# Will this change to a Trainium2 kernel pass its check?

The kernel runs 3 model parts in a row (swinl, fnetl, tinyllama) on the 8 cores of one Trainium2 chip. It is written with Tile and Bass and kept as a source tree under src/, which a build step joins into one file. The check builds it, runs it in the instruction-level simulator with the race detector on, and compares the outputs with a reference. The source before the change passes.

## The change

~~~diff
--- a/src/common/kernel.py
+++ b/src/common/kernel.py
@@ -26,9 +26,10 @@
         for sem, n in self.sent:
             self.pool.wait((sem, n))
         self.pool.mark(self.nc.gpsimd.memset(self.t["tiny"][:, 2:3], 0.0))
-        for name in early:
+        early = dict(early)
+        for name in list(early):
             for other in self.arena.aliases(name):
-                early = {**early, other: early[name]}
+                early.setdefault(other, early[name])
         rest = [t[:] for n, t in self.t.items() if n not in early]
         for lane in (self.pe, self.act, self.dve, self.pool):
             done[lane.sem, lane.n] = list(rest)
--- a/src/common/stream.py
+++ b/src/common/stream.py
@@ -1,4 +1,4 @@
-RING = 8
+RING = 4
 PIECE = 2048
 class Stream:
     def __init__(self, k):
--- a/src/schedule.py
+++ b/src/schedule.py
@@ -47,14 +47,14 @@
     k.stream.until("w_o", k.at["hT5"])
     fnetl_loads.small(k)
     tiny_loads.small(k)
-    k.stream.until("w_dn1")
+    k.stream.until("cos_d0")
     consts.windows(k)
     k.exchange.send("x_got", t["x_got"][:], t["xw"][:], k.at["x0"], k.at["x1"], rearrange="R (S b) h f -> S (R b) h f")
     fnetl_loads.tables(k)
     k.at["y0_zero"] = k.pool.mark(nc.gpsimd.memset(t["y0"][:], 0.0))
     attention.run(k)
     nc.scalar.preload_act_table(ACT.Gelu_apprx_tanh)
-    k.stream.until("cos_d1", k.at["mix2"])
+    k.stream.until("sin_d0", k.at["mix2"])
     oproj.begin(k)
     mix.transpose(k, 0, 7)
     oproj.add(k, 0)
@@ -74,6 +74,7 @@
     consts.pairs(k)
     fnetl_loads.bias_row(k, k.at["x1_1"])
     ln_mid.send(k, "d", k.at["h2cg"])
+    k.stream.until("w_up2_0", k.at["h2cg"])
     tables.transpose(k)
     warm(k, 14, 7, hot)
     mlp.up(k, "c", (4, 5, 6))
@@ -83,13 +84,13 @@
     mlp.up(k, "d", (6, 7))
     k.dve.wait(k.at["y0_zero"])
     mlp.finish(k, "c", 0, ((64, 128),))
-    ln_mid.send(k, "e")
-    k.stream.until("w_dn2", k.at["y0c1"])
+    k.stream.until("w_up30", k.at["y0c1"])
     fourier.residual(k)
     mlp.down(k, "d", (6, 2), (k.act, k.act))
     warm(k, 6, 5, hot)
     fourier.positions(k, 0, 5, k.dve)
     fourier.positions(k, 1, 6, k.act)
+    ln_mid.send(k, "e", k.at["xg1"])
     for i in range(2):
         mlp.send(k, "d", i)
     fourier.channels(k)
@@ -97,12 +98,12 @@
     mlp.up(k, "e", (6, 7, 0))
     mlp.down(k, "e", (6, 0, 2), (k.act, k.act))
     first_norm.send(k, 2, 1)
-    k.stream.until("w_up30", k.at["x1b"])
+    k.stream.until("w_gate2", k.at["x1b"])
     rows.transpose(k, 2, "x1g2", (2, 3))
     first_norm.send(k, 0, 2, k.at["x1g2_1"])
     mlp2.up(k, 2, 3, (0, 1, 6, 5))
     mlp2.down(k, 2, 2, 4, (k.dve, k.act))
-    k.stream.until("w_up31", k.at["part2_2"])
+    k.stream.until("w_up33", k.at["part2_2"])
     for a in range(2):
         rows.transpose(k, a, "x1g0", (2, 3))
     mlp2.up(k, 0, 2, (6, 7))
@@ -111,7 +112,6 @@
     mlp2.add_parts(k, (2,), (0, 1))
     k.at["y1c_own"] = mlp2.second_norm(k, t["y1c"][:], 1)
     rows.send(k, "y1c", t["y1g"], t["y1c"], 2, 1, k.at["y1c_own"])
-    k.stream.until("w_up33", k.at["y1c_own"])
     for a in range(2):
         mlp2.down(k, a, 0, (6, 2)[a], (k.act, k.act))
         mlp2.send(k, a, k.at["y1c_1"])
~~~

## Review

The diff halves RING in src/common/stream.py to 4 and moves several stream.until marks in src/schedule.py. How does class Stream use RING, PIECE and its until arguments to place pieces and order loads?

~~~text
$ cat -n src/common/stream.py | sed -n '1,60p'
1	RING = 8
2	PIECE = 2048
3	class Stream:
4	    def __init__(self, k):
5	        self.k, self.n, self.queue = k, 0, []
6	        self.ring = [k.tc.alloc_semaphore(f"load_{i}") for i in range(RING)]
7	    def add(self, loads):
8	        for name, dst, src in loads:
9	            rows = dst.shape[1] if len(dst.shape) == 3 else 1
10	            step = rows
11	            while step > 1 and 2 * step * dst.shape[-1] > PIECE:
12	                step = -(-step // 2)
13	            for lo in range(0, rows, step):
14	                hi = min(lo + step, rows)
15	                part = (dst, src) if rows == 1 else (dst[:, lo:hi, :], src[:, lo:hi, :])
16	                self.queue.append((name if hi == rows else None, *part))
17	    def until(self, last, *after):
18	        k = self.k
19	        k.sp.wait(*after)
20	        while True:
21	            name, dst, src = self.queue.pop(0)
22	            i, turn = self.n % RING, self.n // RING
23	            self.n += 1
24	            if turn:
25	                k.sp.wait((self.ring[i], 16 * turn))
26	            k.nc.sync.dma_start(out=dst, in_=src).then_inc(self.ring[i], 16)
27	            self.pieces = getattr(self, "pieces", []) + [(self.ring[i], 16 * (turn + 1))]
28	            if name:
29	                k.at[name], self.pieces = self.pieces, []
30	            if name == last:
31	                return
32	class Side:
33	    def __init__(self, k, lane, name):
34	        self.k, self.lane, self.name, self.n = k, lane, name, 0
35	    def load(self, parts, *after):
36	        sem = self.k.tc.alloc_semaphore(f"{self.name}_{self.n}")
37	        self.n += 1
38	        self.lane.wait(*after)
39	        for dst, src in parts:
40	            self.lane.e.dma_start(out=dst, in_=src).then_inc(sem, 16)
41	        return sem, 16 * len(parts)
~~~

Lines 19-27 answer it: a piece on a reused ring semaphore is issued after the preceding increment of 16 arrived, and until first makes sp wait on its after arguments. What order do the moved until marks take in schedule.py, against the calls around them?

~~~text
$ cat -n src/schedule.py | sed -n '1,80p'
1	from src.common import consts
2	from src.common.kernel import Kernel
3	from src.common.types import ACT
4	from src.common.warm import warm
5	from src.fnetl import first_norm, fourier
6	from src.fnetl import loads as fnetl_loads
7	from src.fnetl import mlp as mlp2
8	from src.fnetl import plan as plan2
9	from src.fnetl import rows, tables
10	from src.tinyllama import down, gate_up, inputs
11	from src.tinyllama import loads as tiny_loads
12	from src.tinyllama import plan as plan3
13	from src.swinl import attention, ln_in, ln_mid
14	from src.swinl import loads as swinl_loads
15	from src.swinl import mix, mlp, oproj, plan
16	def run(tc, ins, outs):
17	    k = Kernel(tc, ins)
18	    for p in (consts.PLAN, plan.PLAN, plan2.PLAN, plan3.PLAN):
19	        k.put(p)
20	    done = {}
21	    with tc.tile_critical(name="stack", done=done):
22	        body(k)
23	        arrived = {"y0ng": ("y0ng",), "xg": ("xg0", "xg1"), "y1g": ("y1c_0", "y1c_1", "y1r_0", "y1r_1"), "y2g": [f"y2g_{n}" for n in range(4)]}
24	        k.close(done, {t: [k.at[m] for m in marks] for t, marks in arrived.items()})
25	    y0, y1, y2 = outs
26	    tc.nc.sync.dma_start(out=y0[640:, :].rearrange("(g p) c -> p g c", p=128), in_=k.t["xg"][:])
27	    tc.nc.sync.dma_start(out=y0[:640, :].rearrange("(g p) c -> p g c", p=128), in_=k.t["y0ng"][:])
28	    tc.nc.sync.dma_start(out=y1.rearrange("(a p) c -> p a c", p=128), in_=k.t["y1g"][:])
29	    tc.nc.sync.dma_start(out=y2[:, :], in_=k.t["y2g"][32:, :])
30	def body(k):
31	    nc, t = k.nc, k.t
32	    for loads in (swinl_loads.stream(k), fnetl_loads.stream(k), tiny_loads.stream_gate_up(k), tiny_loads.stream_down(k)):
33	        k.stream.add(loads)
34	    swinl_loads.small(k)
35	    k.stream.until("w_v")
36	    nc.scalar.preload_act_table(ACT.Exp)
37	    consts.first(k)
38	    k.pe.wait(k.at["ident"])
39	    warm(k, 46, 7, t["ident"], 128)
40	    ln_in.normalize(k)
41	    ln_in.columns(k)
42	    warm(k, 8, 7, t["ident"], 128)
43	    consts.reversal(k)
44	    k.at["v_ones"] = k.pool.mark(nc.gpsimd.memset(t["v"][:, :, :, 32:33], 1.0))
45	    nc.gpsimd.remote_dma_hostgen_rebase()
46	    ln_in.transposed(k)
47	    k.stream.until("w_o", k.at["hT5"])
48	    fnetl_loads.small(k)
49	    tiny_loads.small(k)
50	    k.stream.until("w_dn1")
51	    consts.windows(k)
52	    k.exchange.send("x_got", t["x_got"][:], t["xw"][:], k.at["x0"], k.at["x1"], rearrange="R (S b) h f -> S (R b) h f")
53	    fnetl_loads.tables(k)
54	    k.at["y0_zero"] = k.pool.mark(nc.gpsimd.memset(t["y0"][:], 0.0))
55	    attention.run(k)
56	    nc.scalar.preload_act_table(ACT.Gelu_apprx_tanh)
57	    k.stream.until("cos_d1", k.at["mix2"])
58	    oproj.begin(k)
59	    mix.transpose(k, 0, 7)
60	    oproj.add(k, 0)
61	    mix.transpose(k, 1, 4)
62	    oproj.add(k, 1)
63	    mix.transpose(k, 2, 7)
64	    oproj.add(k, 2)
65	    ln_in.more_columns(k)
66	    tables.spread(k, (2, 3, 5, 6))
67	    k.pe.wait(k.at["w_up1"])
68	    hot = t["w_up1"][:].rearrange("p k c -> p (k c)")[:, :512]
69	    warm(k, 4, 7, hot)
70	    ln_mid.normalize(k)
71	    ln_mid.transposed(k)
72	    ln_mid.send(k, "c")
73	    k.stream.until("sin_d1", k.at["h2c"])
74	    consts.pairs(k)
75	    fnetl_loads.bias_row(k, k.at["x1_1"])
76	    ln_mid.send(k, "d", k.at["h2cg"])
77	    tables.transpose(k)
78	    warm(k, 14, 7, hot)
79	    mlp.up(k, "c", (4, 5, 6))
80	    mlp.down(k, "c", (0, 2, 4), (k.dve, k.act))
~~~

Line 50 holds until w_dn1, line 57 cos_d1 after mix2 and line 73 sin_d1 after h2c; the change puts cos_d0 at line 50, where no after is given. Which later marks and consumers stand in the remainder of body, lines 80 to 140?

~~~text
$ cat -n src/schedule.py | sed -n '80,140p'
80	    mlp.down(k, "c", (0, 2, 4), (k.dve, k.act))
81	    for i in range(3):
82	        mlp.send(k, "c", i)
83	    mlp.up(k, "d", (6, 7))
84	    k.dve.wait(k.at["y0_zero"])
85	    mlp.finish(k, "c", 0, ((64, 128),))
86	    ln_mid.send(k, "e")
87	    k.stream.until("w_dn2", k.at["y0c1"])
88	    fourier.residual(k)
89	    mlp.down(k, "d", (6, 2), (k.act, k.act))
90	    warm(k, 6, 5, hot)
91	    fourier.positions(k, 0, 5, k.dve)
92	    fourier.positions(k, 1, 6, k.act)
93	    for i in range(2):
94	        mlp.send(k, "d", i)
95	    fourier.channels(k)
96	    first_norm.run(k)
97	    mlp.up(k, "e", (6, 7, 0))
98	    mlp.down(k, "e", (6, 0, 2), (k.act, k.act))
99	    first_norm.send(k, 2, 1)
100	    k.stream.until("w_up30", k.at["x1b"])
101	    rows.transpose(k, 2, "x1g2", (2, 3))
102	    first_norm.send(k, 0, 2, k.at["x1g2_1"])
103	    mlp2.up(k, 2, 3, (0, 1, 6, 5))
104	    mlp2.down(k, 2, 2, 4, (k.dve, k.act))
105	    k.stream.until("w_up31", k.at["part2_2"])
106	    for a in range(2):
107	        rows.transpose(k, a, "x1g0", (2, 3))
108	    mlp2.up(k, 0, 2, (6, 7))
109	    for i in range(3):
110	        mlp.send(k, "e", i, k.at["red2_2"])
111	    mlp2.add_parts(k, (2,), (0, 1))
112	    k.at["y1c_own"] = mlp2.second_norm(k, t["y1c"][:], 1)
113	    rows.send(k, "y1c", t["y1g"], t["y1c"], 2, 1, k.at["y1c_own"])
114	    k.stream.until("w_up33", k.at["y1c_own"])
115	    for a in range(2):
116	        mlp2.down(k, a, 0, (6, 2)[a], (k.act, k.act))
117	        mlp2.send(k, a, k.at["y1c_1"])
118	    k.stream.until("w_dn3_3", k.at["y1c_1"], k.at["xT1_1"], *(k.at[f"red{b}_sent"] for b in ("c0", "c1", "c2", "d0", "d1")))
119	    inputs.gain(k)
120	    inputs.transposed(k)
121	    inputs.scale(k)
122	    gate_up.matmuls(k, 0, {3: lambda: mlp.finish(k, "d", 6, ((0, 32),), k.at["y0_read"]), 6: lambda: rest_rows(k)})
123	    gate_up.silu(k, 0)
124	    gate_up.matmuls(k, 1, {2: lambda: mlp2.add_parts(k, (0, 1), (6, 7)), 6: lambda: rest_norm(k), 9: lambda: gate_up.transpose(k, 0)})
125	    gate_up.silu(k, 1)
126	    down.first_half(k)
127	    gate_up.transpose(k, 1)
128	    down.second_half(k)
129	    down.finish(k)
130	def rest_rows(k):
131	    mlp.finish(k, "e", 6, ((32, 64), (64, 80)), k.at["y0_read"])
132	    mlp.send_rest(k, k.at["y0d1"], k.at["y0e1"])
133	def rest_norm(k):
134	    done = mlp2.second_norm(k, k.t["y1r"][:], 7)
135	    rows.send(k, "y1r", k.t["y1g"], k.t["y1r"], 0, 2, done)
~~~

The change loads up to cos_d0 at schedule.py line 50, and fnetl_loads.stream is queued second at line 32. In which order does src/fnetl/loads.py queue cos_d0, sin_d0, cos_d1, sin_d1 and the weights?

~~~text
$ cat -n src/fnetl/loads.py | sed -n '1,60p'
1	import concourse.bass as bass
2	from src.fnetl.config import NORM_ROWS
3	from src.swinl.loads import runs, tiled
4	def stream(k):
5	    t, ins, out = k.t, k.ins, []
6	    for name in ("cos_d", "sin_d"):
7	        for i in range(2):
8	            out.append((f"{name}{i}", t[name][:, 4 * i : 4 * i + 4, :], tiled(ins["fnetl_" + name])[:, 4 * i : 4 * i + 4, :]))
9	    for h in range(2):
10	        out.append((f"w_up2_{h}", t["w_up2"][:, 4 * h : 4 * h + 4, :], runs(ins["fnetl_w_m0up"][512 * h : 512 * h + 512, :])))
11	    return out + [("w_dn2", t["w_dn2"][:], runs(ins["fnetl_w_m0down"]))]
12	def tables(k):
13	    t, ins = k.t, k.ins
14	    pid = k.nc.gpsimd.partition_id()
15	    parts = []
16	    for j, name in enumerate(("cos_t", "sin_t")):
17	        for a in range(3):
18	            parts.append((t["t_rows"][16 * a : 16 * a + 16, j, :], ins["fnetl_" + name][bass.ds(pid * 16 + a * 128, 16), :]))
19	    k.at["t_rows"] = k.pool_side.load(parts)
20	def small(k):
21	    parts = [(k.t["rows2"][:, i, :], k.ins["fnetl_" + name][:].unsqueeze(0)) for i, name in enumerate(NORM_ROWS)]
22	    parts.append((k.t["b_up2b"][:], k.ins["fnetl_b_m0up"].rearrange("(p k) -> p k", p=128)))
23	    k.at["rows2"] = k.sp_side.load(parts)
24	def bias_row(k, *after):
25	    k.at["b_dn2"] = k.sp_side.load([(k.t["b_dn2"][:], k.ins["fnetl_b_m0down"][:].unsqueeze(0))], *after)
~~~

schedule.py lines 80-134 show the later marks; loads.py lines 6-11 queue cos_d0, cos_d1, sin_d0, sin_d1, w_up2_0, w_up2_1, w_dn2. The change loads cos_d0 without mix2 and sin_d0 after mix2. What does the plan module imported at schedule.py line 8 place for cos_d, sin_d, w_up2 and w_dn2, and over which tiles?

~~~text
$ cat -n src/fnetl/plan.py | sed -n '1,50p'
1	from src.common.types import BF16, F32
2	PLAN = [
3	    ("cos_d", "w_dft", 0, [128, 8, 1024], BF16),
4	    ("sin_d", "w_dft", 16384, [128, 8, 1024], BF16),
5	    ("w_up2", "w_mlp2", 0, [128, 8, 512], BF16),
6	    ("w_dn2", "w_mlp2", 8192, [128, 4, 1024], BF16),
7	    ("rows2", "w_mlp2", 0, [1, 4, 1024], BF16),
8	    ("t_rows", "w_mlp2", 8192, [48, 2, 384], BF16),
9	    ("g_a0", "x2", 12288, [128, 512], BF16),
10	    ("b_a0", "x2", 13312, [128, 512], BF16),
11	    ("g_b0", "x2", 14336, [128, 512], BF16),
12	    ("b_b0", "x2", 15360, [128, 512], BF16),
13	    ("y1r", "x2", 16384, [128, 512], BF16),
14	    ("b_up2b", "const", 5280, [128, 4], BF16),
15	    ("b_up2", "const", 5312, [128, 4], F32),
16	    ("st3", "const", 5344, [128, 6], F32),
17	    ("mv3", "const", 5376, [128, 8], F32),
18	    ("tT", "w_o", 0, [128, 3, 2, 64], BF16),
19	    ("pq", "w_o", 768, [128, 6, 2, 64], BF16),
20	    ("b_dn2", "w_o", 2304, [1, 1024], BF16),
21	    ("x1f", "w_o", 4352, [128, 512], F32),
22	    ("x1b", "w_o", 6400, [128, 512], BF16),
23	    ("y1c", "w_o", 7424, [128, 512], BF16),
24	    ("t1", "w_in", 19200, [128, 512], F32),
25	    ("x1g", "w_l3", 45056, [128, 3, 1024], BF16),
26	    ("xT", "w_dft", 0, [128, 8, 3, 128], BF16),
27	    ("hid2", "w_dft", 6144, [128, 4, 3, 128], BF16),
28	    ("part2", "w_dft", 9216, [128, 3, 1024], BF16),
29	    ("red2", "x1", 7680, [128, 3, 1024], BF16),
30	    ("y1g", "x1", 13824, [128, 3, 1024], BF16),
31	]
~~~

The imports at schedule.py line 15 give src/swinl/plan.py as the plan of the first model, whose tiles live while cos_d0 would now be loaded. Which tiles does it place, and at which offsets?

~~~text
$ cat -n src/swinl/plan.py | sed -n '1,70p'
1	from src.common.types import BF16, F32
2	PLAN = [
3	    ("w_q", "w_in", 0, [128, 6, 384], BF16),
4	    ("w_k", "w_in", 4608, [128, 6, 384], BF16),
5	    ("w_v", "w_in", 9216, [128, 6, 384], BF16),
6	    ("vtab", "w_in", 13824, [128, 3, 480], BF16),
7	    ("w_o", "w_o", 0, [128, 6, 768], BF16),
8	    ("w_up1", "w_mlp1", 0, [128, 6, 384], BF16),
9	    ("w_dn1", "w_mlp1", 4608, [128, 3, 768], BF16),
10	    ("colb", "const", 1152, [128, 48], BF16),
11	    ("rows", "const", 1248, [6, 128], BF16),
12	    ("cols", "const", 1504, [128, 60], F32),
13	    ("b_o", "const", 1760, [1, 768], BF16),
14	    ("b_dn1", "const", 3296, [1, 768], BF16),
15	    ("st1", "const", 4832, [128, 2, 12], F32),
16	    ("mv1", "const", 4928, [128, 2, 4], F32),
17	    ("mx", "const", 4960, [128, 6, 4], F32),
18	    ("rs", "const", 5056, [128, 3, 8], F32),
19	    ("st2", "const", 5152, [128, 12], F32),
20	    ("mv2", "const", 5216, [128, 4], F32),
21	    ("xw", "w_in", 16704, [128, 2, 768], BF16),
22	    ("p", "w_in", 19776, [128, 2, 4, 256], BF16),
23	    ("xn", "x1", 0, [128, 2, 768], BF16),
24	    ("hT", "x1", 3072, [128, 6, 256], BF16),
25	    ("qT", "x1", 6144, [128, 3, 256], BF16),
26	    ("kT", "x1", 7680, [128, 3, 256], BF16),
27	    ("v", "x1", 9216, [128, 2, 12, 33], BF16),
28	    ("pT", "x1", 10816, [128, 2, 8, 128], BF16),
29	    ("mix", "x1", 14912, [128, 3, 2, 128], BF16),
30	    ("mix_got", "x1", 17984, [128, 3, 2, 128], BF16),
31	    ("mixT", "x1", 19520, [128, 2, 3, 4, 32], BF16),
32	    ("x_got", "x1", 21056, [128, 2, 768], BF16),
33	    ("b_v", "x1", 24128, [1, 384], BF16),
34	    ("x1", "x2", 0, [128, 768], F32),
35	    ("xn2", "x2", 3072, [128, 768], BF16),
36	    ("y0", "x2", 4608, [128, 768], BF16),
37	    ("h2c", "x2", 6144, [128, 6, 48], BF16),
38	    ("h2d", "x2", 6720, [128, 6, 32], BF16),
39	    ("h2e", "x2", 7104, [128, 6, 48], BF16),
40	    ("h2cg", "w_l3", 45056, [128, 8, 6, 48], BF16),
41	    ("hidc", "w_l3", 49664, [128, 3, 3, 128], BF16),
42	    ("partc", "w_l3", 51968, [128, 3, 768], BF16),
43	    ("redc", "w_l3", 56576, [128, 3, 768], BF16),
44	    ("h2dg", "w_l3", 61184, [128, 8, 6, 32], BF16),
45	    ("hidd", "w_l3", 64256, [128, 3, 2, 128], BF16),
46	    ("partd", "w_l3", 65792, [128, 2, 768], BF16),
47	    ("h2eg", "w_in", 0, [128, 8, 6, 48], BF16),
48	    ("hide", "w_in", 4608, [128, 3, 3, 128], BF16),
49	    ("parte", "w_in", 6912, [128, 3, 768], BF16),
50	    ("rede", "w_in", 11520, [128, 3, 768], BF16),
51	    ("redd", "w_in", 16128, [128, 2, 768], BF16),
52	    ("xg", "x2", 7680, [128, 3, 768], BF16),
53	    ("y0ng", "x1", 0, [128, 5, 768], BF16),
54	]
~~~

plan.py answers: rows2 lies on w_up2 (w_mlp2 byte 0), t_rows on w_dn2 (8192), xT, hid2 and part2 on cos_d. swinl/plan.py places nothing in w_dft or w_mlp2. Open: w_up2_0 overwriting rows2; early cos_d; the xg1 wait blocking. Who touches rows2, t_rows, xg marks and these regions?

~~~text
$ grep -rnE 'rows2|t_rows|"xg|w_dft|w_mlp2|NORM_ROWS|MARGIN|bcast|"h2cg"' src
src/swinl/mlp.py:57:            k.exchange.send(f"xg{n}", t["xg"][:, :, c], t["y0"][80:128, c], done, repeat="R (a b) f -> S (R b) a f", sizes={"a": 3})
src/swinl/plan.py:40:    ("h2cg", "w_l3", 45056, [128, 8, 6, 48], BF16),
src/swinl/plan.py:52:    ("xg", "x2", 7680, [128, 3, 768], BF16),
src/schedule.py:23:        arrived = {"y0ng": ("y0ng",), "xg": ("xg0", "xg1"), "y1g": ("y1c_0", "y1c_1", "y1r_0", "y1r_1"), "y2g": [f"y2g_{n}" for n in range(4)]}
src/schedule.py:26:    tc.nc.sync.dma_start(out=y0[640:, :].rearrange("(g p) c -> p g c", p=128), in_=k.t["xg"][:])
src/schedule.py:76:    ln_mid.send(k, "d", k.at["h2cg"])
src/schedule.py:122:    gate_up.matmuls(k, 0, {3: lambda: mlp.finish(k, "d", 6, ((0, 32),), k.at["y0_read"]), 6: lambda: rest_rows(k)})
src/schedule.py:130:def rest_rows(k):
src/common/arena.py:7:    "w_dft": 32768,
src/common/arena.py:8:    "w_mlp2": 16384,
src/tinyllama/plan.py:9:    ("hT3", "w_dft", 15360, [128, 16, 128], BF16),
src/tinyllama/plan.py:10:    ("th", "w_dft", 19456, [128, 704], F32),
src/tinyllama/plan.py:11:    ("gated", "w_dft", 22272, [128, 704], F32),
src/tinyllama/plan.py:12:    ("hid3", "w_dft", 25088, [128, 704], BF16),
src/tinyllama/plan.py:13:    ("hidT3", "w_dft", 26496, [128, 6, 128], BF16),
src/tinyllama/plan.py:14:    ("part3", "w_dft", 28032, [128, 2048], BF16),
src/fnetl/config.py:1:NORM_ROWS = ("g_a0", "b_a0", "g_b0", "b_b0")
src/fnetl/tables.py:2:from src.fnetl.config import NORM_ROWS
src/fnetl/tables.py:6:    k.pe.wait(k.at["t_rows"])
src/fnetl/tables.py:10:            inst = nc.tensor.transpose(tv[:, a, j, :], t["t_rows"][:, j, 128 * a : 128 * a + 128], t["ident"][:48, :48])
src/fnetl/tables.py:11:    k.dve.wait(k.pe.mark(inst), k.at["tT_zero"], k.at["rows2"])
src/fnetl/tables.py:18:    k.pe.wait(k.at["rows2"], k.at["consts"])
src/fnetl/tables.py:19:    for i, (name, b) in enumerate(zip(NORM_ROWS, banks)):
src/fnetl/tables.py:23:            inst = nc.tensor.matmul(out[64 * h : 64 * h + 64, :], lhsT=t["ones"][:, :64], rhs=t["rows2"][:, i, 512 * h : 512 * h + 512], start=True, stop=True)
src/fnetl/plan.py:3:    ("cos_d", "w_dft", 0, [128, 8, 1024], BF16),
src/fnetl/plan.py:4:    ("sin_d", "w_dft", 16384, [128, 8, 1024], BF16),
src/fnetl/plan.py:5:    ("w_up2", "w_mlp2", 0, [128, 8, 512], BF16),
src/fnetl/plan.py:6:    ("w_dn2", "w_mlp2", 8192, [128, 4, 1024], BF16),
src/fnetl/plan.py:7:    ("rows2", "w_mlp2", 0, [1, 4, 1024], BF16),
src/fnetl/plan.py:8:    ("t_rows", "w_mlp2", 8192, [48, 2, 384], BF16),
src/fnetl/plan.py:26:    ("xT", "w_dft", 0, [128, 8, 3, 128], BF16),
src/fnetl/plan.py:27:    ("hid2", "w_dft", 6144, [128, 4, 3, 128], BF16),
src/fnetl/plan.py:28:    ("part2", "w_dft", 9216, [128, 3, 1024], BF16),
src/fnetl/loads.py:2:from src.fnetl.config import NORM_ROWS
src/fnetl/loads.py:18:            parts.append((t["t_rows"][16 * a : 16 * a + 16, j, :], ins["fnetl_" + name][bass.ds(pid * 16 + a * 128, 16), :]))
src/fnetl/loads.py:19:    k.at["t_rows"] = k.pool_side.load(parts)
src/fnetl/loads.py:21:    parts = [(k.t["rows2"][:, i, :], k.ins["fnetl_" + name][:].unsqueeze(0)) for i, name in enumerate(NORM_ROWS)]
src/fnetl/loads.py:23:    k.at["rows2"] = k.sp_side.load(parts)
src/fnetl/fourier.py:5:    k.pe.wait(k.at[f"xg{n}"], k.at["tT"])
src/fnetl/fourier.py:10:            inst = nc.tensor.matmul(out[:, m, :], lhsT=t["xg"][:, a, 128 * f : 128 * f + 128], rhs=t["tT"][:, a].rearrange("p j c -> p (j c)"), start=a == 0, stop=a == 2)
~~~

The grep answers: rows2 is read by PE matmuls at tables.py line 23, t_rows by transposes at line 10; the xg marks come from swinl/mlp.py line 57, and no src/tinyllama/plan.py line above starts below 15360 in w_dft. Now w_up30, w_gate2, w_up31 and w_up33 load earlier: where in w_l3 do they lie?

~~~text
$ grep -rnE '^    \("|def stream|append|return |w_gate|w_up3|w_dn3' src/tinyllama
src/tinyllama/down.py:8:        inst = nc.tensor.matmul(k.arena.bank(BANKS[n]), lhsT=t["hidT3"][:w, m, :], rhs=t["w_dn3"][:w, m, 512 * n : 512 * n + 512], start=m == 0, stop=m == HID_TILES - 1)
src/tinyllama/down.py:9:    return inst
src/tinyllama/down.py:12:    k.pe.wait(k.at["hidT3_0"], k.at["w_dn3_0"], k.at["w_dn3_1"])
src/tinyllama/down.py:17:    k.pe.wait(k.at["hidT3_1"], *(k.at[f"w_dn3_{i}"] for i in range(4)))
src/tinyllama/plan.py:3:    ("w_gate", "w_l3", 0, [128, 16, 704], BF16),
src/tinyllama/plan.py:4:    ("w_up3", "w_l3", 22528, [128, 16, 704], BF16),
src/tinyllama/plan.py:5:    ("w_dn3", "w_l3", 45056, [128, 6, 2048], BF16),
src/tinyllama/plan.py:6:    ("g_colb", "const", 7168, [128, 16], BF16),
src/tinyllama/plan.py:7:    ("g_col", "const", 7424, [128, 16], F32),
src/tinyllama/plan.py:8:    ("ms", "const", 7488, [128, 8], F32),
src/tinyllama/plan.py:9:    ("hT3", "w_dft", 15360, [128, 16, 128], BF16),
src/tinyllama/plan.py:10:    ("th", "w_dft", 19456, [128, 704], F32),
src/tinyllama/plan.py:11:    ("gated", "w_dft", 22272, [128, 704], F32),
src/tinyllama/plan.py:12:    ("hid3", "w_dft", 25088, [128, 704], BF16),
src/tinyllama/plan.py:13:    ("hidT3", "w_dft", 26496, [128, 6, 128], BF16),
src/tinyllama/plan.py:14:    ("part3", "w_dft", 28032, [128, 2048], BF16),
src/tinyllama/plan.py:15:    ("red3", "w_in", 0, [128, 2048], BF16),
src/tinyllama/plan.py:16:    ("y2", "w_in", 21248, [128, 512], BF16),
src/tinyllama/plan.py:17:    ("square", "w_in", 22272, [128, 1024], BF16),
src/tinyllama/plan.py:18:    ("y2g", "x1", 19968, [128, 2048], BF16),
src/tinyllama/loads.py:2:def stream_down(k):
src/tinyllama/loads.py:5:        out.append((f"w_dn3_{i}", t["w_dn3"][:, lo:hi, :], tiled(src[128 * lo : 128 * hi, :])))
src/tinyllama/loads.py:6:    return out + [("w_dn3_3", t["w_dn3"][:64, 5, :], src[640:, :])]
src/tinyllama/loads.py:7:def stream_gate_up(k):
src/tinyllama/loads.py:10:        for name, src in (("w_gate", "tinyllama_w_gate"), ("w_up3", "tinyllama_w_up")):
src/tinyllama/loads.py:12:            out.append((f"{name}{i}", t[name][:, 4 * i : 4 * i + 4, :], rows))
src/tinyllama/loads.py:13:    return out
src/tinyllama/gate_up.py:10:        k.pe.wait(k.at[f"hT3_{kt}"], k.at[f"w_gate{kt // 4}"], k.at[f"w_up3{kt // 4}"])
src/tinyllama/gate_up.py:11:        for b, w in zip(BANKS[c], ("w_gate", "w_up3")):
~~~

tinyllama/plan.py answers: w_gate and w_up3 span w_l3 0 to 45056, exactly where h2cg begins, and y2g starts at x1 19968, inside mixT, which also meets y1g. The earlier gate loads thus need no wait there. The first hunk alters which marks mixT gets: what does Kernel.close do with early?

~~~text
$ cat -n src/common/kernel.py | sed -n '1,60p'
1	from src.common.arena import Arena
2	from src.common.exchange import Exchange
3	from src.common.lanes import Lane
4	from src.common.stream import Side, Stream
5	class Kernel:
6	    def __init__(self, tc, ins):
7	        self.tc, self.nc, self.ins = tc, tc.nc, ins
8	        nc = tc.nc
9	        self.pe, self.act, self.dve = Lane(tc, nc.tensor, "pe"), Lane(tc, nc.scalar, "act"), Lane(tc, nc.vector, "dve")
10	        self.pool, self.sp = Lane(tc, nc.gpsimd, "pool"), Lane(tc, nc.sync, "sp")
11	        self.arena = Arena(nc)
12	        self.t, self.at, self.sent = {}, {}, []
13	        self.bank_free = {b: () for b in range(8)}
14	        self.stream, self.exchange = Stream(self), Exchange(self)
15	        self.act_side, self.pool_side, self.sp_side = Side(self, self.act, "aside"), Side(self, self.pool, "pside"), Side(self, self.sp, "sside")
16	    def put(self, plan):
17	        for name, zone, offset, shape, dtype in plan:
18	            self.t[name] = self.arena.put(name, zone, offset, shape, dtype)
19	    def take(self, *banks):
20	        for b in banks:
21	            self.pe.wait(*self.bank_free[b])
22	    def give(self, marks, *banks):
23	        for b in banks:
24	            self.bank_free[b] = tuple(marks)
25	    def close(self, done, early):
26	        for sem, n in self.sent:
27	            self.pool.wait((sem, n))
28	        self.pool.mark(self.nc.gpsimd.memset(self.t["tiny"][:, 2:3], 0.0))
29	        for name in early:
30	            for other in self.arena.aliases(name):
31	                early = {**early, other: early[name]}
32	        rest = [t[:] for n, t in self.t.items() if n not in early]
33	        for lane in (self.pe, self.act, self.dve, self.pool):
34	            done[lane.sem, lane.n] = list(rest)
35	        for name, marks in early.items():
36	            for sem, n in marks:
37	                done.setdefault((sem, n), []).append(self.t[name][:])
~~~

Kernel.close answers: here each tile named in early keeps its own marks in both forms, and setdefault alters an alias of two early tiles, here mixT. Open is rows2 under w_up2_0, loaded after h2cg rather than y0c1. Where in tables.py do the PE matmuls over rows2 stand, and does any later engine still read rows2 or t_rows?

~~~text
$ cat -n src/fnetl/tables.py | sed -n '1,40p'
1	from src.common.types import BF16
2	from src.fnetl.config import NORM_ROWS
3	def transpose(k):
4	    nc, t = k.nc, k.t
5	    k.take(7)
6	    k.pe.wait(k.at["t_rows"])
7	    tv = k.arena.bank(7, dtype=BF16)[:, : 3 * 96].rearrange("p (a j c) -> p a j c", j=2, c=48)
8	    for a in range(3):
9	        for j in range(2):
10	            inst = nc.tensor.transpose(tv[:, a, j, :], t["t_rows"][:, j, 128 * a : 128 * a + 128], t["ident"][:48, :48])
11	    k.dve.wait(k.pe.mark(inst), k.at["tT_zero"], k.at["rows2"])
12	    nc.vector.tensor_copy(t["b_up2"][:], t["b_up2b"][:])
13	    nc.vector.tensor_copy(t["tT"][:, :, 0, :48], tv[:, :, 0, :])
14	    k.at["tT"] = k.dve.mark(nc.vector.tensor_scalar_mul(t["tT"][:, :, 1, :48], tv[:, :, 1, :], -1.0))
15	    k.give([k.at["tT"]], 7)
16	def spread(k, banks):
17	    nc, t = k.nc, k.t
18	    k.pe.wait(k.at["rows2"], k.at["consts"])
19	    for i, (name, b) in enumerate(zip(NORM_ROWS, banks)):
20	        k.take(b)
21	        out = k.arena.bank(b)
22	        for h in range(2):
23	            inst = nc.tensor.matmul(out[64 * h : 64 * h + 64, :], lhsT=t["ones"][:, :64], rhs=t["rows2"][:, i, 512 * h : 512 * h + 512], start=True, stop=True)
24	        k.act.wait(k.pe.mark(inst))
25	        k.at[name] = k.act.mark(nc.scalar.copy(t[name][:], out))
26	        k.give([k.at[name]], b)
~~~

tables.py answers: rows2 is read by PE matmuls at line 23 within spread, t_rows at line 10; schedule.py runs spread before ln_mid.transposed, and sp waits for h2c at line 73. Open: whether h2c is marked after later PE work, and whether send e waiting for xg1 can block. What order and waits do ln_mid.transposed and ln_mid.send make?

~~~text
$ cat -n src/swinl/ln_mid.py | sed -n '1,60p'
1	from src.common import norm
2	from src.common.types import ACT, BF16, OP
3	from src.swinl.config import BATCHES, EPS
4	from src.swinl.ln_in import col
5	def normalize(k):
6	    nc, t = k.nc, k.t
7	    for n in range(2):
8	        y = k.arena.bank(n)[:, :384]
9	        k.dve.wait(k.at[f"x1_{n}"])
10	        m = k.dve.mark(nc.vector.bn_stats(out=t["st2"][:, 6 * n : 6 * n + 6], in_=y))
11	        k.act.wait(m)
12	        k.at[f"x1s{n}"] = k.act.mark(nc.scalar.copy(t["x1"][:, 384 * n : 384 * n + 384], y))
13	        k.give([k.at[f"x1s{n}"]], n)
14	    ready = norm.finish(k, t["st2"][:], t["mv2"][:], EPS, m)
15	    m = norm.shift(k, t["mv2"][:], ready)
16	    k.act.wait(m, k.at["x1s1"])
17	    k.at["xn2_1"] = k.act.mark(nc.scalar.activation(t["xn2"][:, 384:], t["x1"][:, 384:], ACT.Identity, bias=t["mv2"][:, 2:3], scale=t["mv2"][:, 1:2]))
18	    k.dve.wait(k.at["x1s0"])
19	    k.at["xn2_0"] = k.dve.mark(nc.vector.tensor_scalar(out=t["xn2"][:, :384], in0=t["x1"][:, :384], scalar1=t["mv2"][:, 0:1], scalar2=t["mv2"][:, 1:2], op0=OP.subtract, op1=OP.mult))
20	def transposed(k):
21	    nc, t = k.nc, k.t
22	    banks = []
23	    xn = t["xn2"][:].rearrange("p (c k) -> p k c", k=6)
24	    k.pe.wait(k.at["xn2_0"], k.at["xn2_1"])
25	    for half in range(2):
26	        b = 2 + half
27	        k.take(b)
28	        pt = k.arena.bank(b, dtype=BF16).rearrange("p (k c) -> p k c", c=128)
29	        for j in range(3):
30	            kt = 3 * half + j
31	            inst = nc.tensor.transpose(pt[:, j, :], xn[:, kt, :], t["ident"][:])
32	        (k.dve, k.act)[half].wait(k.pe.mark(inst), k.at["cols"])
33	        banks.append(pt)
34	    for batch, (lo, hi) in BATCHES.items():
35	        for j in range(3):
36	            src, dst = [b[:, j, 16 * lo : 16 * hi] for b in banks], t["h2" + batch]
37	            a = k.dve.mark(nc.vector.tensor_scalar(out=dst[:, j, :], in0=src[0], scalar1=col(k, "g_m", j), scalar2=col(k, "b_m", j), op0=OP.mult, op1=OP.add))
38	            b = k.act.mark(nc.scalar.activation(dst[:, 3 + j, :], src[1], ACT.Identity, bias=col(k, "b_m", 3 + j), scale=col(k, "g_m", 3 + j)))
39	        k.at["h2" + batch] = [a, b]
40	    k.give([a], 2)
41	    k.give([b], 3)
42	def send(k, batch, *after):
43	    src, dst = k.t["h2" + batch][:].rearrange("p k c -> p (k c)"), k.t[f"h2{batch}g"][:].rearrange("p r k c -> p r (k c)")
44	    k.exchange.send(f"h2{batch}g", dst, src, k.at["h2" + batch], *after, repeat="R p c -> S p R c")
~~~

ln_mid.py lines 32-39 answer: h2c follows PE transposes that come after spread, so sp's h2c wait covers the rows2 reads. Its send hands the extra xg1 mark to exchange.send. Which engine waits there, on which semaphores, and could the xg1 wait alter a shared count?

~~~text
$ grep -rnE . src/common/exchange.py
1:class Exchange:
2:    def __init__(self, k):
3:        self.k, self.n = k, 0
4:    def send(self, name, dst, src, *after, **form):
5:        k, tc = self.k, self.k.tc
6:        got, sent = tc.alloc_semaphore(f"got_{self.n}", fresh=True), tc.alloc_semaphore(f"sent_{self.n}")
7:        self.n += 1
8:        k.pool.wait(*after)
9:        i = k.nc.gpsimd.remote_dma_broadcast_einops(dst, src, remote_sem=got, local_sem=sent, **form)
10:        k.at[name] = got, i.ins.remote_sem_inc()
11:        k.at[name + "_sent"] = sent, k.nc.gpsimd.remote_dma_broadcast_local_sem_inc
12:        k.sent.append(k.at[name + "_sent"])
~~~

exchange.py answers: pool waits on the after marks at line 8 and each send has its own got and sent semaphores (line 6), so counts are not shared. The xg send lies in swinl/mlp.py line 57; the lines around it were not read, so its place in finish for batch c is likely. No hazard was found to fire. Does the changed kernel pass the check?

## Verdict

1. The change uses four load semaphores, advances loads, delays send e behind xg1 and alters alias marks in close.
2. Ring: stream.py 22-27 waits for 16*turn before reusing a semaphore, at any RING. Queue order is unchanged, and loads.py 6-11 agrees with the new marks. Closed.
3. Early cos_d and sin_d: the w_dft grep shows xT, hid2, part2 and tinyllama tiles as the other tenants, likely all later. Zones being disjoint in arena.py is likely, not read.
4. Weightiest: w_up2_0 fills w_mlp2 bytes 0-4096 (4*512*2), over rows2, formerly after y0c1. rows2 is read at tables.py 23 by PE in spread, before ln_mid.transposed (schedule.py 66, 71). h2c (ln_mid.py 32-39) waits for later PE transposes; sp waits for h2c at schedule.py 73. Ordered. t_rows starts at 8192; w_dn2 still waits for y0c1. Closed.
5. Early w_gate and w_up3 end at w_l3 22528+22528 = 45056, where h2cg starts. Closed.
6. send e waits on pool (exchange.py 8). xg is sent at mlp.py 57, likely from finish c at schedule.py 85, before it; h2eg is likely needed first at line 97. No cycle was seen; the body of finish is unread, so this is open but light.
7. close: tiles in early keep their marks; mixT, meeting y1g and y2g, takes y1g's instead. Its effect on the output DMAs is likely harmless.

Forecast: passes.

## The check

~~~text
tile_stack_swinl_fnetl_tinyllama.py: 37 modules, 1284 lines
Relative error of output 0 in the simulator: 4.184e-03
Relative error of output 1 in the simulator: 5.141e-03
Relative error of output 2 in the simulator: 6.487e-03
1 passed
~~~

## What the pass rests on

The check passed. The rows2 reads in tables.spread rest on sp waiting for h2c and h2cg before w_up2_0; without those two, sp still waits for mix2 and, in bias_row, for x1_1. Where are x1_1 and mix2 marked, so that it is known whether either comes after the PE matmuls of spread?

~~~text
$ grep -rnE 'x1_|k\.sp\.wait|sp_side|f"mix|"x1"|spread\(|def wait|def mark' src
src/swinl/mix.py:11:    k.at[f"mix{m}"] = k.dve.mark(nc.vector.tensor_tensor(out=out, in0=pm[:, :, :, :32], in1=rs.unsqueeze(3).to_broadcast([128, 2, 4, 32]), op=OP.mult))
src/swinl/mix.py:12:    k.give([k.at[f"mix{m}"]], 6 + m % 2)
src/swinl/mix.py:13:    k.exchange.send(f"mix_got{m}", t["mix_got"][:, m], t["mix"][:, m], k.at[f"mix{m}"], rearrange="R (S b) i c -> S (R b) i c")
src/swinl/mix.py:17:    k.pe.wait(k.at[f"mix_got{m}"])
src/swinl/mix.py:25:        k.at[f"mixT{m}"] = copy(k, lane, dst, pt[:, i, :].rearrange("p (w h b) -> p w h b", h=2, b=16))
src/swinl/mix.py:26:    k.give([k.at[f"mixT{m}"]], bank)
src/swinl/ln_mid.py:9:        k.dve.wait(k.at[f"x1_{n}"])
src/swinl/ln_mid.py:12:        k.at[f"x1s{n}"] = k.act.mark(nc.scalar.copy(t["x1"][:, 384 * n : 384 * n + 384], y))
src/swinl/ln_mid.py:17:    k.at["xn2_1"] = k.act.mark(nc.scalar.activation(t["xn2"][:, 384:], t["x1"][:, 384:], ACT.Identity, bias=t["mv2"][:, 2:3], scale=t["mv2"][:, 1:2]))
src/swinl/ln_mid.py:19:    k.at["xn2_0"] = k.dve.mark(nc.vector.tensor_scalar(out=t["xn2"][:, :384], in0=t["x1"][:, :384], scalar1=t["mv2"][:, 0:1], scalar2=t["mv2"][:, 1:2], op0=OP.subtract, op1=OP.mult))
src/swinl/mlp.py:53:            done = k.dve.mark(nc.vector.tensor_tensor(out=t["y0"][r0:r1, c], in0=out[r0:r1, :], in1=t["x1"][r0:r1, c], op=OP.add))
src/swinl/plan.py:23:    ("xn", "x1", 0, [128, 2, 768], BF16),
src/swinl/plan.py:24:    ("hT", "x1", 3072, [128, 6, 256], BF16),
src/swinl/plan.py:25:    ("qT", "x1", 6144, [128, 3, 256], BF16),
src/swinl/plan.py:26:    ("kT", "x1", 7680, [128, 3, 256], BF16),
src/swinl/plan.py:27:    ("v", "x1", 9216, [128, 2, 12, 33], BF16),
src/swinl/plan.py:28:    ("pT", "x1", 10816, [128, 2, 8, 128], BF16),
src/swinl/plan.py:29:    ("mix", "x1", 14912, [128, 3, 2, 128], BF16),
src/swinl/plan.py:30:    ("mix_got", "x1", 17984, [128, 3, 2, 128], BF16),
src/swinl/plan.py:31:    ("mixT", "x1", 19520, [128, 2, 3, 4, 32], BF16),
src/swinl/plan.py:32:    ("x_got", "x1", 21056, [128, 2, 768], BF16),
src/swinl/plan.py:33:    ("b_v", "x1", 24128, [1, 384], BF16),
src/swinl/plan.py:34:    ("x1", "x2", 0, [128, 768], F32),
src/swinl/plan.py:53:    ("y0ng", "x1", 0, [128, 5, 768], BF16),
src/swinl/oproj.py:12:    k.pe.wait(k.at["w_o"], k.at[f"mixT{m}"])
src/swinl/oproj.py:23:            k.at[f"x1_{n}"] = k.pe.mark(inst)
src/schedule.py:52:    k.exchange.send("x_got", t["x_got"][:], t["xw"][:], k.at["x0"], k.at["x1"], rearrange="R (S b) h f -> S (R b) h f")
src/schedule.py:66:    tables.spread(k, (2, 3, 5, 6))
src/schedule.py:75:    fnetl_loads.bias_row(k, k.at["x1_1"])
src/common/arena.py:10:    "x1": 25600,
src/common/stream.py:19:        k.sp.wait(*after)
src/common/stream.py:25:                k.sp.wait((self.ring[i], 16 * turn))
src/common/lanes.py:4:    def mark(self, inst):
src/common/lanes.py:8:    def wait(self, *marks):
src/common/consts.py:45:    pool.wait(k.at["x1_1"])
src/common/kernel.py:15:        self.act_side, self.pool_side, self.sp_side = Side(self, self.act, "aside"), Side(self, self.pool, "pside"), Side(self, self.sp, "sside")
src/tinyllama/plan.py:18:    ("y2g", "x1", 19968, [128, 2048], BF16),
src/tinyllama/loads.py:16:    k.at["g_colb"] = k.sp_side.load([(k.t["g_colb"][:].rearrange("p (h k) -> p h k", h=2), src)])
src/fnetl/tables.py:16:def spread(k, banks):
src/fnetl/plan.py:29:    ("red2", "x1", 7680, [128, 3, 1024], BF16),
(43 lines in all)
~~~

The result shows x1_1 marked by PE at oproj.py line 23, which schedule.py runs before spread at line 66, and mix marks at mix.py line 11, earlier still. So neither covers the rows2 matmuls. Does the check fail when sp loses both the h2c and the h2cg wait ahead of w_up2_0?

w_up2_0 lies on bytes 0 to 4096 of w_mlp2, over half of rows2, which PE matmuls read at tables.py line 23. The h2c wait before sin_d1 and the h2cg wait before w_up2_0 each put that overwrite behind PE transposes later than spread. Without both, the engine marks left to sp are hT5 (schedule.py line 47), mix2 and x1_1, all marked before spread, so the DMA write and the matmul reads of rows2 should be unordered and the race detector should report them.

~~~diff
--- a/src/schedule.py
+++ b/src/schedule.py
@@ -70,11 +70,11 @@
     ln_mid.normalize(k)
     ln_mid.transposed(k)
     ln_mid.send(k, "c")
-    k.stream.until("sin_d1", k.at["h2c"])
+    k.stream.until("sin_d1")
     consts.pairs(k)
     fnetl_loads.bias_row(k, k.at["x1_1"])
     ln_mid.send(k, "d", k.at["h2cg"])
-    k.stream.until("w_up2_0", k.at["h2cg"])
+    k.stream.until("w_up2_0")
     tables.transpose(k)
     warm(k, 14, 7, hot)
     mlp.up(k, "c", (4, 5, 6))
~~~

Data race: the race detector likely reports RaceCondition between the sp DMA write of w_up2_0 and a PE matmul reading rows2 in tables.spread, at the same bytes of w_mlp2.

~~~text
tile_stack_swinl_fnetl_tinyllama.py: 37 modules, 1284 lines
E   concourse.bass_interp.WorkerRaceCondition: Worker process crashed during simulation: 1 (exit code 1), 2 (exit code 1), 4 (exit code 1), 5 (exit code 1), 6 (exit code 1), 7 (exit code 1)
E   Worker 1 raised bass_rust.RaceCondition: Single-core race (core 0)
E   WRITE(timed_kernel/w_up2_157) without proper synchronization with prior op READ(timed_kernel/rows2_159) which is PE instruction #310, but this WRITE is only synchronized with PE instructions through #309. The current op is SDMA packets on HWDGE queue of SP (qSPDynamicHW) engines 0,1,2,3,4,5,6,7,8,9,10,11,12,13,14,15 (#54 on engine 0).
E   Prior Instruction I-897 :  PE Matmult wait:S[sside_0]>=80 out=[dt.float32@arena_psum_set+1024:[[4096, 64], [1, 512]]] in=[dt.bfloat16@timed_kernel/rows2_159_set:[[4096, 1], [1, 512]], dt.bfloat16@timed_kernel/ones_97_set:[[128, 1], [1, 64]]] start_tensor_calc=True stop_tensor_calc=True tile_size=(32, 64) tile_position=(0, 0)  layer=timed_kernel
E   Current Instruction I-1007 :  SP DMACopy wait:S[load_3]>=176 out=[dt.bfloat16@timed_kernel/w_up2_157_set:[[4096, 128], [1, 1024]]] in=[dt.bfloat16@fnetl_w_m0up_set:[[2048, 128], [1, 1024]]] queue=qSPDynamicHW mode=Copy oob_is_err=True cce_op=AluOpType.bypass single_packet=False ant_dge_precooked=True  update:S[load_3]+=16 layer=timed_kernel
E   Prior READ AP: PhysicalAccessPattern(ap=[[4096, 1], [1, 512]], offset=0, dtype=dt.bfloat16, dynamic_ap_info=None, memref='timed_kernel/rows2_159', memsetref='timed_kernel/rows2_159_set', shape_register=None, bass_ap=None)
E   Current WRITE AP: PhysicalAccessPattern(ap=[[4096, 128], [1, 1024]], offset=0, dtype=dt.bfloat16, dynamic_ap_info=None, memref='timed_kernel/w_up2_157', memsetref='timed_kernel/w_up2_157_set', shape_register=None, bass_ap=None)
E   Shadow view of prior READ:605
E   Shadow view of current WRITE:637
E   Prior Instruction Traceback:
E     File "test_sim_stack_swinl_fnetl_tinyllama.py", line 1161, in test_tile_stack_swinl_fnetl_tinyllama
E       _rtest()
E     File "test_sim_stack_swinl_fnetl_tinyllama.py", line 867, in test_tile_stack_swinl_fnetl_tinyllama
E       _ret = tile_stack_swinl_fnetl_tinyllama_kernel(tc, ins, outs)
E     File "src/main.py:6, in tile_stack_swinl_fnetl_tinyllama_kernel
E       schedule__run(tc, ins, outs)
E     File "src/schedule.py:22, in schedule__run
E       schedule__body(k)
E     File "src/schedule.py:66, in schedule__body
E       fnetl_tables__spread(k, (2, 3, 5, 6))
E     File "src/fnetl/tables.py:23, in fnetl_tables__spread
E       inst = nc.tensor.matmul(out[64 * h : 64 * h + 64, :], lhsT=t["ones"][:, :64], rhs=t["rows2"][:, i, 512 * h : 512 * h + 512], start=True, stop=True)
E   Current Instruction Traceback:
E     File "test_sim_stack_swinl_fnetl_tinyllama.py", line 1161, in test_tile_stack_swinl_fnetl_tinyllama
E       _rtest()
E     File "test_sim_stack_swinl_fnetl_tinyllama.py", line 867, in test_tile_stack_swinl_fnetl_tinyllama
E       _ret = tile_stack_swinl_fnetl_tinyllama_kernel(tc, ins, outs)
E     File "src/main.py:6, in tile_stack_swinl_fnetl_tinyllama_kernel
E       schedule__run(tc, ins, outs)
E     File "src/schedule.py:22, in schedule__run
E       schedule__body(k)
E     File "src/schedule.py:77, in schedule__body
E       k.stream.until("w_up2_0")
E     File "src/common/stream.py:26, in until
E       k.nc.sync.dma_start(out=dst, in_=src).then_inc(self.ring[i], 16)
E   caused by RuntimeError: in instruction I-1007: OpDebugInfo(OpDebugInfoData { op_name: None, tensorizer_id: None, filename: Some("tile_stack_swinl_fnetl_tinyllama.py"), lineno: Some(107), bass_funcname: Some("common_stream__Stream.until"), kernel_name: Some("test_tile_stack_swinl_fnetl_tinyllama:timed_kernel"), 
E   (The other workers' errors are in this exception's `raised`, and on stderr.)
1 failed
~~~

## Why

In src/fnetl/plan.py, w_up2 and rows2 both start at byte 0 of w_mlp2, and PE matmuls in tables.spread (src/fnetl/tables.py line 23) read rows2. In the changed src/schedule.py, sp waits for h2c before sin_d1 and for h2cg before w_up2_0; h2c is marked after PE transposes that follow spread. With both waits removed, the check reported RaceCondition between the w_up2_0 write and a rows2 matmul read: the write was synchronized with PE through #309, the read was #310. The runs do not isolate which wait suffices, nor do they test RING, the later send e or the alias marks separately. To carry away: with sp waiting for h2c ahead of w_up2_0 the check passed, before and after the change, and with the h2c and h2cg waits both gone it failed.

Read before the verdict: src/common/stream.py:1-60, src/schedule.py:1-80, src/schedule.py:80-140, src/fnetl/loads.py:1-60, src/fnetl/plan.py:1-50, src/swinl/plan.py:1-70, src/common/kernel.py:1-60, src/fnetl/tables.py:1-40, src/swinl/ln_mid.py:1-60.
